# Will this change to a Trainium2 kernel pass its check?

The kernel runs 3 model parts in a row (pythia, gemma, granited) on the 8 cores of one Trainium2 chip. It is written with Tile and Bass and kept as a source tree under src/, which a build step joins into one file. The check builds it, runs it in the instruction-level simulator with the race detector on, and compares the outputs with a reference. The source before the change passes.

## The change

~~~diff
--- a/src/common/columns.py
+++ b/src/common/columns.py
@@ -3,37 +3,31 @@
 from src.common.order import run_script
 from src.common.sums import add_on_dve, add_on_pe
 class Columns:
-    def __init__(self, layer, window, plan, got, residual, output, late, stored_by_all):
-        self.L, self.window, self.plan, self.got, self.residual = layer, window, plan, got, residual
-        self.output, self.stored_by_all = output, stored_by_all
-        widths = [c for regions in plan for region in regions for c in region]
-        self.late = len(widths) - late
+    def __init__(self, layer, window, plan, got, residual, output, late, by_all):
+        self.L, self.window, self.got, self.residual, self.output = layer, window, got, residual, output
+        widths = [c for _, _, split in plan for c in split]
         self.pitch = 2 * CORES * max(widths)
         self.rooms = [max(widths[n::2]) for n in range(2)]
-        self.count, self.last = 0, []
+        self.chunks = []
+        for n, (i, f0, split) in enumerate(plan):
+            region = Region(self, i, f0, sum(split) * CORES, n >= len(plan) - by_all)
+            for k, c in enumerate(split):
+                count = len(self.chunks)
+                self.chunks.append(Chunk(region, count, sum(split[:k]), c, count >= len(widths) - late))
     @staticmethod
     def arrivals(plan):
-        return sum(1 + len(region) for regions in plan for region in regions)
-    def run_tile(self, i, script, matmuls, others):
-        chunks, f0 = [], 0
-        for split in self.plan[i]:
-            region = Region(self, i, f0, sum(split) * CORES)
-            for k, c in enumerate(split):
-                chunks.append(Chunk(region, self.count, sum(split[:k]), c, self.count >= self.late))
-                self.count += 1
-            f0 += region.width
-        of = lambda k: chunks[k : k + 1] if k >= 0 else self.last
+        return sum(1 + len(split) for _, _, split in plan)
+    def run(self, script, matmuls, others):
         run_script(script, {
-            "m": lambda k: [matmuls(chunk) for chunk in of(k)],
-            "s": lambda k: [chunk.scatter() for chunk in of(k)],
-            "r": lambda k: [chunk.reduce() for chunk in of(k)],
-            "g": lambda k: [chunk.region.gather() for chunk in of(k)],
+            "m": lambda k: matmuls(self.chunks[k]),
+            "s": lambda k: self.chunks[k].scatter(),
+            "r": lambda k: self.chunks[k].reduce(),
+            "g": lambda k: self.chunks[k].region.gather(),
             **others,
         })
-        self.last = chunks[-1:]
 class Region:
-    def __init__(self, columns, i, f0, width):
-        self.columns, self.i, self.f0, self.width = columns, i, f0, width
+    def __init__(self, columns, i, f0, width, by_all):
+        self.columns, self.i, self.f0, self.width, self.by_all = columns, i, f0, width, by_all
         self.c, self.slot = width // CORES, f0 // CORES
         self.got, self.every = columns.got[:, i, f0 : f0 + width], columns.output.tile[:, i, f0 : f0 + width]
         self.mine = None
@@ -41,19 +35,19 @@
         columns, c = self.columns, self.c
         columns.window.gather(self.every.rearrange("p (r c) -> p r c", c=c), self.mine[:, 0:c], GATHER)
         where = slice(self.i * P, (self.i + 1) * P), slice(self.f0, self.f0 + self.width)
-        by_all = self.i == len(columns.plan) - 1 and self.f0 >= columns.stored_by_all
-        columns.window.behind_arrival(columns.output.store(where, self.every, by_all))
+        columns.window.behind_arrival(columns.output.store(where, self.every, self.by_all))
 class Chunk:
     def __init__(self, region, n, at, c, late):
         self.region, self.n, self.at, self.c, self.late = region, n, at, c, late
         self.width = c * CORES
         self.got = region.got[:, at * CORES : at * CORES + self.width].rearrange("p (r c) -> p r c", c=c)
-    def of_weight(self, w, f, width):
+    def of_weight(self, w, first, f, width):
         r = self.region
+        f0 = r.f0 - first
         if self.c == r.c:
-            return w[:, r.f0 + f : r.f0 + f + width]
+            return w[:, f0 + f : f0 + f + width]
         ranks = slice(f // self.c, (f + width) // self.c)
-        return w[:, r.f0 : r.f0 + r.width].rearrange("p (r c) -> p r c", c=r.c)[:, ranks, self.at : self.at + self.c]
+        return w[:, f0 : f0 + r.width].rearrange("p (r c) -> p r c", c=r.c)[:, ranks, self.at : self.at + self.c]
     def place_part(self):
         columns = self.region.columns
         self.part = columns.L.place("part", [P, self.width], BF16, self.n % 3 * columns.pitch)
--- a/src/gemma/plan.py
+++ b/src/gemma/plan.py
@@ -15,7 +15,7 @@
     "tables": area(166.25, 3.25, "p_out", "g_late"),
     "x_rows": area(169.5, 2.25, "p_out", "g_late"),
     "sums": area(171.75, 2.75, "p_out", "r2e"),
-    "w_gu0": area(0, 27, "g_attn", "r0c"),
+    "w_gu0": area(0, 27, "p_outb", "r0c"),
     "recv_o": area(27, 18, "g_attn", "g_mid"),
     "part_o": area(45, 9, "g_attn", "g_mid"),
     "xT": area(57.5, 13.5, "g_attn", "g_k"),
--- a/src/gemma/stage_attention.py
+++ b/src/gemma/stage_attention.py
@@ -66,6 +66,5 @@
     L.qT = L.place("qT", [P, 2, NCH, TC], BF16)
     L.kT = L.place("kT", [P, 2, NCH, TC], BF16)
     L.kv_mine = L.place("kv_mine", [P, NCH, 2, TC], BF16)
-    L.loads.until("gate_up00")
     run_script(STEPS, {**TABLE, **others, "open_end": open_first}, L, nc=L.nc)
 
--- a/src/pythia/loads.py
+++ b/src/pythia/loads.py
@@ -2,6 +2,7 @@
 from src.common.stream import Load
 from src.common.weights import Weight, by_partition
 from src.pythia.config import D, FC, HW, K, KT, MIX_TILES, MT, NT, Q, V
+from src.pythia.plan import SPLIT
 HALVES = ((0, KT // 2), (KT // 2, KT))
 UP_CUTS = tuple((k, k + 4) for k in range(0, KT, 4))
 DOWN_CUTS = tuple((m, m + 2) for m in range(0, MT, 2))
@@ -39,9 +40,14 @@
         L.w_up.load(by_partition(L.ins["w_up"])),
     ]
 def late_loads(L):
-    w_o = L.tile("w_o", [P, 3, D], BF16, "w_o")
-    L.w_down = Weight(L, "w_down", D, DOWN_CUTS)
-    down = L.w_down.load(by_partition(L.ins["w_down"]))
-    moves = [(w_o[0 : r1 - r0, n, :], L.ins["w_o"][r0:r1, :]) for n, (r0, r1) in enumerate(MIX_TILES)]
-    return [Load("late", [w_o, *down.tiles], moves + down.moves)]
+    L.w_down, L.w_o = [], []
+    for half in range(2):
+        cols = slice(half * SPLIT, (half + 1) * SPLIT)
+        w_o = L.tile(f"w_o{half}", [P, 3, SPLIT], BF16, f"w_o{half}")
+        w_down = Weight(L, f"w_down{half}", SPLIT, DOWN_CUTS)
+        L.w_o.append(w_o)
+        L.w_down.append(w_down)
+        down = w_down.load(by_partition(L.ins["w_down"])[:, :, cols])
+        moves = [(w_o[0 : r1 - r0, n, :], L.ins["w_o"][r0:r1, cols]) for n, (r0, r1) in enumerate(MIX_TILES)]
+        yield Load(f"late{half}", [w_o, *down.tiles], moves + down.moves)
 
--- a/src/pythia/plan.py
+++ b/src/pythia/plan.py
@@ -15,17 +15,19 @@
     "prob": area(165, 8, "p_attn", "p_up"),
     "pt": area(173, 4, "p_attn", "p_up"),
     "qkt": area(177, 8, "p_norm", "p_up"),
-    "mixt": area(185, 3, "p_attn", "p_out"),
+    "mixt": area(185, 3, "p_attn", "p_outb"),
     "mix": area(188, 1.25, "p_attn", "p_up"),
     "tables": area(189.25, 3.75, "p_norm", "p_up"),
-    "small": area(193, 13.75, "p_norm", "p_out"),
-    "w_down": area(0, 50, "p_up", "p_out"),
-    "w_o": area(127.5, 15, "p_up", "p_out"),
-    "hid": area(142.5, 10, "p_up", "p_out"),
-    "xbs": area(50, 5, "p_out"),
-    "xs": area(55, 2.5, "p_out"),
-    "got": area(57.5, 20, "p_out"),
-    "part": area(174.5, 10.5, "p_out"),
+    "small": area(193, 13.75, "p_norm", "p_outb"),
+    "w_down0": area(0, 25, "p_up", "p_out"),
+    "w_o0": area(25, 7.5, "p_up", "p_out"),
+    "w_down1": area(32.5, 25, "p_up", "p_outb"),
+    "w_o1": area(127.5, 7.5, "p_up", "p_outb"),
+    "hid": area(142.5, 10, "p_up", "p_outb"),
+    "xbs": area(135, 5, "p_out", "p_outb"),
+    "xs": area(140, 2.5, "p_out", "p_outb"),
+    "got": area(57.5, 20, "p_out", "p_outb"),
+    "part": area(174.5, 7.5, "p_out", "p_outb"),
     "warming": banks(7, 1, "p_norm"),
     "vectors": banks(0, 1, "p_norm"),
     "angles": banks(4, 1, "p_norm"),
@@ -36,9 +38,11 @@
     "scores": banks(0, 8, "p_attn", "p_up"),
     "mixed": banks(0, 3, "p_attn", "p_up"),
     "up": banks(0, 2, "p_up"),
-    "summed": banks(0, 8, "p_out"),
+    "summed": banks(0, 8, "p_out", "p_outb"),
 }
 SCORES, MIXED = (0, 1, 4, 4), (0, 0, 2, 2)
-CHUNKS = (((224,), (96,)),) * (NT - 1) + (((96,), (112, 64), (32, 16)),)
-WINDOWS = {"out_window": Spec({"got": ("got", [P, NT, D])}, Columns.arrivals(CHUNKS))}
+SPLIT = D // 2
+REGIONS = [(i, 0, (160,)) for i in range(NT)] + [(i, SPLIT, (160,)) for i in range(NT - 1)]
+REGIONS += [(NT - 1, SPLIT, (96,)), (NT - 1, SPLIT + 768, (48, 16))]
+WINDOWS = {"out_window": Spec({"got": ("got", [P, NT, D])}, Columns.arrivals(REGIONS))}
 
--- a/src/pythia/stage_attention.py
+++ b/src/pythia/stage_attention.py
@@ -26,7 +26,7 @@
     run_script(BESIDE_QKV, {**TABLE, "n": mlp_norm}, L, bulk=qkv_woven(L))
 def run_up(L):
     L.copy = L.nc.vector.tensor_copy
-    L.stream.follow("pythia", late_loads(L)).until("late")
+    L.stream.follow("pythia", late_loads(L)).until("late1")
     alloc_hid(L)
     run_script(BESIDE_UP, TABLE, L, bulk=up_woven(L))
     up_alone(L)
--- a/src/pythia/stage_out.py
+++ b/src/pythia/stage_out.py
@@ -4,10 +4,10 @@
 from src.common.names import ALU, BF16, CORES, F32, P
 from src.common.pe import accumulate
 from src.pythia.config import D, HW, MIX_TILES, NT
-from src.pythia.plan import CHUNKS
-SCRIPT = "m0 s0 r-1 g-1 m1 s1 r0 g0"
-LAST_SCRIPT = (
-    "m0 s0 r-1 g-1 m1 s1 r0 g0 m2 s2 r1 m3 s3 m4 s4 tx00 tx01 xe00 xe01 r2 g2 tx02 xe02 k0 r3 v0 r4 g4 qa0"
+from src.pythia.plan import REGIONS, SPLIT
+SCRIPT = (
+    "m0 s0 gain m1 s1 r0 g0 m2 s2 r1 g1 m3 half s3 r2 g2 m4 s4 r3 g3 m5 s5 r4 g4 m6 s6 r5 g5 m7 s7 r6 g6 m8 s8 m9 s9 "
+    "tx00 tx01 xe00 xe01 r7 g7 tx02 xe02 k0 r8 v0 r9 g9 qa0"
 )
 def load_residual(L):
     nc, ins = L.nc, L.ins
@@ -18,35 +18,33 @@
     xbs = L.tile("xbs", [P, NT, HW], F32, "xbs")
     bias = L.small("bias_s", [P, HW], F32)
     for tiles in (slice(0, NT - 1), slice(NT - 1, NT)):
-        at = f0 = 0
-        for c in map(sum, CHUNKS[tiles][0]):
+        for _, f0, split in [region for region in REGIONS if region[0] == tiles.start]:
+            c, at = sum(split), f0 // CORES
             cols = bass.ds(pid * c + f0, c)
             L.stream.load(nc.sync, xs[:, tiles, at : at + c], x[:, tiles, cols])
             for n, name in enumerate(("b_o", "b_down")):
                 L.stream.load(nc.sync, bs[:, n, at : at + c], ins[name][cols].partition_broadcast(P))
-            at, f0 = at + c, f0 + c * CORES
         nc.gpsimd.tensor_tensor(out=bias[:], in0=bs[:, 0, :], in1=bs[:, 1, :], op=ALU.add)
         for t in range(NT)[tiles]:
             nc.gpsimd.tensor_tensor(out=xbs[:, t, :], in0=xs[:, t, :], in1=bias[:], op=ALU.add)
 def begin(L):
     L.y = Output.place(L, "y0", [P, NT, D])
     L.open_window("out_window", L.y.tile)
-    L.columns = Columns(L, L.out_window, CHUNKS, L.got, L.xbs, L.y, late=3, stored_by_all=768)
+    L.columns = Columns(L, L.out_window, REGIONS, L.got, L.xbs, L.y, late=3, by_all=2)
     L.next_bank = 2
-def run_tile(L, i, others):
-    L.columns.run_tile(i, SCRIPT if i < NT - 1 else LAST_SCRIPT, lambda chunk: chunk_matmuls(L, chunk), others)
+def run(L, others):
+    L.columns.run(SCRIPT, lambda chunk: chunk_matmuls(L, chunk), others)
 def chunk_matmuls(L, chunk):
-    tok = slice(chunk.region.i * P, (chunk.region.i + 1) * P)
-    part = chunk.place_part()
+    r = chunk.region
+    tok, half = slice(r.i * P, (r.i + 1) * P), r.f0 // SPLIT
+    part, w_o, w_down = chunk.place_part(), L.w_o[half], L.w_down[half]
     w = max(w for w in range(1, 513) if chunk.width % w == 0)
     for f in range(0, chunk.width, w):
         ps = L.bank("summed", (P, w), n=L.next_bank % 8)
         L.next_bank += 1
-        pairs = [
-            (L.mixt[0 : r1 - r0, j, tok], chunk.of_weight(L.w_o[0 : r1 - r0, j, :], f, w))
-            for j, (r0, r1) in enumerate(MIX_TILES)
-        ]
-        pairs += [(hid[:, m_, tok], chunk.of_weight(L.w_down[m], f, w)) for m, (hid, m_) in enumerate(L.hid)]
+        of = lambda rows: chunk.of_weight(rows, half * SPLIT, f, w)
+        pairs = [(L.mixt[0 : r1 - r0, j, tok], of(w_o[0 : r1 - r0, j, :])) for j, (r0, r1) in enumerate(MIX_TILES)]
+        pairs += [(hid[:, m_, tok], of(w_down[m])) for m, (hid, m_) in enumerate(L.hid)]
         accumulate(L.nc, ps[:], pairs)
         L.nc.scalar.copy(part[:, f : f + w], ps[:])
 
--- a/src/schedule.py
+++ b/src/schedule.py
@@ -9,15 +9,17 @@
 from src.pythia import stage_attention as pythia_attention
 from src.pythia import stage_norm as pythia_norm
 from src.pythia import stage_out as pythia_out
-from src.pythia.config import NT
 from src.pythia.plan import WINDOWS
-STAGES = "p_norm p_attn p_up p_out g_attn g_k g_o g_mid g_late g_d0 g_d1 g_d2 g_d3 g_rows".split()
+STAGES = "p_norm p_attn p_up p_out p_outb g_attn g_k g_o g_mid g_late g_d0 g_d1 g_d2 g_d3 g_rows".split()
 STAGES += [f"r{l}{part}" for l in range(3) for part in "abcde"]
 SHARED = {
     "consts": area(206.75, 1, "p_norm", "r2e"),
     "y0": area(77.5, 20, "p_out", "g_attn"),
     "y1": area(161.5, 4.5, "g_late", "r0a"),
 }
+def half(program, gemma):
+    program.arena.enter("p_outb")
+    gemma.loads.until("gate_up00")
 def run(program):
     enter = program.arena.enter
     pythia, gemma, granited = Layer(program, "pythia", WINDOWS), Gemma(program), Granited(program)
@@ -31,11 +33,9 @@
     gemma.load_early()
     pythia_out.begin(pythia)
     gemma.build_early()
-    first = gemma_attention.first_steps(gemma, pythia.y)
-    for i in range(NT):
-        pythia_out.run_tile(pythia, i, first)
-        if i == 0:
-            spread_gain_a(gemma)
+    pythia_out.run(pythia, {
+        **gemma_attention.first_steps(gemma, pythia.y), "gain": lambda: spread_gain_a(gemma), "half": lambda: half(program, gemma),
+    })
     enter("g_attn")
     gemma_attention.run(gemma, {"early": lambda L: granited.load_early()})
     enter("g_d0")
~~~

## Review

No result has been printed yet; the change splits the Pythia output stage into two column halves, adds stage p_outb and moves several areas. Which stages and areas does src/pythia/plan.py give before the change, and which neighbours share their bytes?

~~~text
$ cat -n src/pythia/plan.py | sed -n '1,60p'
1	from src.common.arena import area, banks
2	from src.common.columns import Columns
3	from src.common.exchange import Spec
4	from src.common.names import P
5	from src.pythia.config import D, NT
6	AREAS = {
7	    "w_qkv": area(0, 37.5, "p_norm", "p_attn"),
8	    "ha": area(37.5, 20, "p_norm", "p_attn"),
9	    "w_up": area(57.5, 50, "p_norm", "p_up"),
10	    "hm": area(107.5, 20, "p_norm", "p_up"),
11	    "x": area(127.5, 20, "p_norm"),
12	    "xn": area(147.5, 10, "p_norm"),
13	    "qkv": area(157.5, 7.5, "p_norm", "p_up"),
14	    "rows": area(165, 7.5, "p_norm"),
15	    "prob": area(165, 8, "p_attn", "p_up"),
16	    "pt": area(173, 4, "p_attn", "p_up"),
17	    "qkt": area(177, 8, "p_norm", "p_up"),
18	    "mixt": area(185, 3, "p_attn", "p_out"),
19	    "mix": area(188, 1.25, "p_attn", "p_up"),
20	    "tables": area(189.25, 3.75, "p_norm", "p_up"),
21	    "small": area(193, 13.75, "p_norm", "p_out"),
22	    "w_down": area(0, 50, "p_up", "p_out"),
23	    "w_o": area(127.5, 15, "p_up", "p_out"),
24	    "hid": area(142.5, 10, "p_up", "p_out"),
25	    "xbs": area(50, 5, "p_out"),
26	    "xs": area(55, 2.5, "p_out"),
27	    "got": area(57.5, 20, "p_out"),
28	    "part": area(174.5, 10.5, "p_out"),
29	    "warming": banks(7, 1, "p_norm"),
30	    "vectors": banks(0, 1, "p_norm"),
31	    "angles": banks(4, 1, "p_norm"),
32	    "biases": banks(6, 2, "p_norm"),
33	    "x_turned": banks(4, 3, "p_norm"),
34	    "proj": banks(0, 8, "p_norm", "p_attn"),
35	    "turned": banks(3, 1, "p_norm", "p_up"),
36	    "scores": banks(0, 8, "p_attn", "p_up"),
37	    "mixed": banks(0, 3, "p_attn", "p_up"),
38	    "up": banks(0, 2, "p_up"),
39	    "summed": banks(0, 8, "p_out"),
40	}
41	SCORES, MIXED = (0, 1, 4, 4), (0, 0, 2, 2)
42	CHUNKS = (((224,), (96,)),) * (NT - 1) + (((96,), (112, 64), (32, 16)),)
43	WINDOWS = {"out_window": Spec({"got": ("got", [P, NT, D])}, Columns.arrivals(CHUNKS))}
~~~

The change also lets w_gu0 of Gemma start at p_outb instead of g_attn. Which areas does src/gemma/plan.py place, and at which offsets and stages do they overlap the Pythia areas?

~~~text
$ cat -n src/gemma/plan.py | sed -n '1,80p'
1	from src.common.arena import area, banks
2	from src.common.exchange import Spec
3	from src.common.names import CORES, P
4	from src.gemma.config import DS, NCH, TC
5	AREAS = {
6	    "w_k": area(97.5, 4.5, "p_out", "g_k"),
7	    "w_v": area(102, 4.5, "p_out", "g_k"),
8	    "w_q": area(106.5, 9, "p_out", "g_k"),
9	    "w_o": area(115.5, 9, "p_out", "g_mid"),
10	    "rotary": area(124.5, 2, "p_out", "g_mid"),
11	    "gain_row": area(152.5, 4.5, "p_out", "g_attn"),
12	    "gain_a": area(157, 4.5, "p_out", "g_k"),
13	    "kv_all": area(161.5, 4, "p_out", "g_o"),
14	    "mask": area(165.5, 0.75, "p_out", "g_o"),
15	    "tables": area(166.25, 3.25, "p_out", "g_late"),
16	    "x_rows": area(169.5, 2.25, "p_out", "g_late"),
17	    "sums": area(171.75, 2.75, "p_out", "r2e"),
18	    "w_gu0": area(0, 27, "g_attn", "r0c"),
19	    "recv_o": area(27, 18, "g_attn", "g_mid"),
20	    "part_o": area(45, 9, "g_attn", "g_mid"),
21	    "xT": area(57.5, 13.5, "g_attn", "g_k"),
22	    "qT": area(71, 2, "g_attn", "g_o"),
23	    "kT": area(73, 2, "g_attn", "g_o"),
24	    "kv_mine": area(75, 2, "g_attn", "g_o"),
25	    "h2T0": area(127.5, 4.5, "g_attn", "g_late"),
26	    "h2T": area(132, 13.5, "g_attn", "r1e"),
27	    "a_work": area(174.5, 14, "g_attn", "g_late"),
28	    "q_work": area(193, 4, "g_attn", "g_o"),
29	    "junk": area(147.5, 5, "g_attn"),
30	    "xT_first": area(188.5, 4.5, "p_out", "g_attn"),
31	    "small": area(198.5, 8.25, "g_attn", "r2e"),
32	    "w_gu1a": area(77.5, 13.5, "g_k", "r1c"),
33	    "w_gu1b": area(91, 13.5, "g_o", "r1c"),
34	    "w_gu2a": area(57.5, 13.5, "g_o", "r1e"),
35	    "w_gu2b": area(104.5, 10.5, "g_o", "r1e"),
36	    "w_gu2c": area(147.5, 3, "g_o", "r1e"),
37	    "act0": area(145.5, 1, "g_mid", "g_late"),
38	    "act1": area(145.5, 1.5, "g_rows", "r1e"),
39	    "hid0": area(54.25, 2.25, "g_mid", "g_d3"),
40	    "hid1": area(47.5, 6.75, "g_rows", "r2e"),
41	    "w_down00": area(150.5, 10.25, "g_o", "g_d0"),
42	    "w_down01": area(115.5, 10.25, "g_late", "g_d1"),
43	    "w_down02": area(27, 10.25, "g_late", "g_d2"),
44	    "w_down03": area(37.25, 10.25, "g_late", "g_d3"),
45	    "w_down10": area(77.5, 10.25, "r1d", "r2e"),
46	    "w_down11": area(57.5, 10.25, "r2a", "r2e"),
47	    "w_down12": area(104.5, 10.25, "r2a", "r2e"),
48	    "w_down13": area(132, 10.25, "r2a", "r2e"),
49	    "recv0": area(188.5, 4.5, "g_late", "r2e"),
50	    "recv1": area(87.75, 4.5, "r1d", "r2e"),
51	    "recv2": area(92.25, 4.5, "r1d", "r2e"),
52	    "recv3": area(96.75, 4.5, "r1d", "r2e"),
53	    "part": area(193, 4.5, "g_d0", "r2e"),
54	    "o_mine": area(174.5, 2.25, "g_d0", "r2e"),
55	    "work": area(176.75, 3.5, "g_d0", "r2e"),
56	    "rows2": area(142.25, 4.5, "r2c", "r2e"),
57	    "rows3": area(161.5, 4.5, "r2c", "r2e"),
58	    "acc": banks(0, 4, "p_out", "g_late"),
59	    "turned": banks(4, 2, "p_out", "g_late"),
60	    "short": banks(6, 2, "p_out", "g_late"),
61	    "acc_beside": banks(0, 2, "g_d0", "r2e"),
62	    "turned_beside": banks(2, 1, "g_d0", "r2e"),
63	    "short_beside": banks(3, 1, "g_d0", "r2e"),
64	}
65	GATE_UP = (
66	    ((0, 18, "w_gu0"),), ((0, 9, "w_gu1a"), (9, 18, "w_gu1b")),
67	    ((0, 9, "w_gu2a"), (9, 16, "w_gu2b"), (16, 18, "w_gu2c")),
68	)
69	SCRATCH = {
70	    "junk": {"junk": 1}, "q_work": {"by_cos": 1, "by_sin": 1, "rotated": 4},
71	    "a_work": {
72	        "s": 2, "prob": 2, "probT": 2, "mix_mine": 2, "yg": 2, "junk_y": 1, "h2": 1, "h2_left": 1, "x1t": 3,
73	        "neg_max": 3, "sums": 3, "inv": 3, "st": 4, "su": 4, "r1": 4, "r2": 4,
74	    },
75	}
76	WINDOWS = {
77	    "pair": Spec({
78	        "kv_all": ("kv_all", [P, NCH, 2, 2, TC]),
79	        "x_rows": ("x_rows", [P, NCH, DS]),
80	    }, arrivals=2 * NCH, counted=True),
~~~

The plans put w_gu0 at 0 for 27, over the new w_down0 (0, 25) and w_o0 (25, 7.5), which end with p_out; xbs and xs move to 135 and 140. How do chunks take parts, received slots and sums in src/common/columns.py?

~~~text
$ cat -n src/common/columns.py | sed -n '1,77p'
1	from src.common.exchange import GATHER, SCATTER
2	from src.common.names import ALU, BF16, CORES, F32, P
3	from src.common.order import run_script
4	from src.common.sums import add_on_dve, add_on_pe
5	class Columns:
6	    def __init__(self, layer, window, plan, got, residual, output, late, stored_by_all):
7	        self.L, self.window, self.plan, self.got, self.residual = layer, window, plan, got, residual
8	        self.output, self.stored_by_all = output, stored_by_all
9	        widths = [c for regions in plan for region in regions for c in region]
10	        self.late = len(widths) - late
11	        self.pitch = 2 * CORES * max(widths)
12	        self.rooms = [max(widths[n::2]) for n in range(2)]
13	        self.count, self.last = 0, []
14	    @staticmethod
15	    def arrivals(plan):
16	        return sum(1 + len(region) for regions in plan for region in regions)
17	    def run_tile(self, i, script, matmuls, others):
18	        chunks, f0 = [], 0
19	        for split in self.plan[i]:
20	            region = Region(self, i, f0, sum(split) * CORES)
21	            for k, c in enumerate(split):
22	                chunks.append(Chunk(region, self.count, sum(split[:k]), c, self.count >= self.late))
23	                self.count += 1
24	            f0 += region.width
25	        of = lambda k: chunks[k : k + 1] if k >= 0 else self.last
26	        run_script(script, {
27	            "m": lambda k: [matmuls(chunk) for chunk in of(k)],
28	            "s": lambda k: [chunk.scatter() for chunk in of(k)],
29	            "r": lambda k: [chunk.reduce() for chunk in of(k)],
30	            "g": lambda k: [chunk.region.gather() for chunk in of(k)],
31	            **others,
32	        })
33	        self.last = chunks[-1:]
34	class Region:
35	    def __init__(self, columns, i, f0, width):
36	        self.columns, self.i, self.f0, self.width = columns, i, f0, width
37	        self.c, self.slot = width // CORES, f0 // CORES
38	        self.got, self.every = columns.got[:, i, f0 : f0 + width], columns.output.tile[:, i, f0 : f0 + width]
39	        self.mine = None
40	    def gather(self):
41	        columns, c = self.columns, self.c
42	        columns.window.gather(self.every.rearrange("p (r c) -> p r c", c=c), self.mine[:, 0:c], GATHER)
43	        where = slice(self.i * P, (self.i + 1) * P), slice(self.f0, self.f0 + self.width)
44	        by_all = self.i == len(columns.plan) - 1 and self.f0 >= columns.stored_by_all
45	        columns.window.behind_arrival(columns.output.store(where, self.every, by_all))
46	class Chunk:
47	    def __init__(self, region, n, at, c, late):
48	        self.region, self.n, self.at, self.c, self.late = region, n, at, c, late
49	        self.width = c * CORES
50	        self.got = region.got[:, at * CORES : at * CORES + self.width].rearrange("p (r c) -> p r c", c=c)
51	    def of_weight(self, w, f, width):
52	        r = self.region
53	        if self.c == r.c:
54	            return w[:, r.f0 + f : r.f0 + f + width]
55	        ranks = slice(f // self.c, (f + width) // self.c)
56	        return w[:, r.f0 : r.f0 + r.width].rearrange("p (r c) -> p r c", c=r.c)[:, ranks, self.at : self.at + self.c]
57	    def place_part(self):
58	        columns = self.region.columns
59	        self.part = columns.L.place("part", [P, self.width], BF16, self.n % 3 * columns.pitch)
60	        return self.part
61	    def scatter(self):
62	        src = self.part[:].rearrange("p (s c) -> p s c", c=self.c)
63	        self.region.columns.window.scatter(self.got, src, SCATTER)
64	    def reduce(self):
65	        r, columns, c = self.region, self.region.columns, self.c
66	        L, nc = columns.L, columns.L.nc
67	        if self.late:
68	            total = L.bank("summed", (P, c), n=self.n % 8)[:]
69	            add_on_pe(nc, total, [L.ident[:]] * CORES, self.got)
70	        else:
71	            scratch = L.small(f"scratch{self.n % 2}", [P, 4, columns.rooms[self.n % 2]], F32)[:, :, 0:c]
72	            total, first = add_on_dve(nc, scratch, self.got)
73	            columns.window.behind_arrival(first)
74	        if r.mine is None:
75	            r.mine = L.small(f"mine{self.n % 3}", [P, columns.residual.shape[-1]], BF16)
76	        residual = columns.residual[:, r.i, r.slot + self.at : r.slot + self.at + c]
77	        nc.vector.tensor_tensor(out=r.mine[:, self.at : self.at + c], in0=total, in1=residual, op=ALU.add)
~~~

The plans show areas bounded by first and last stage names. What does src/common/arena.py check when a stage is entered, and how does it hand old bytes to a new tile?

~~~text
$ cat -n src/common/arena.py | sed -n '1,80p'
1	from itertools import combinations
2	from typing import NamedTuple
3	import concourse.bass as bass
4	from src.common.names import F32, P, size_of
5	KB = 1024
6	SBUF_BYTES = 831 * 256
7	BANK = 2048
8	PSUM_BYTES = 8 * BANK
9	DMA_ALIGN = 256
10	class Area(NamedTuple):
11	    start: int
12	    size: int
13	    first: str
14	    last: str
15	    banks: bool = False
16	    def meets(self, other):
17	        return self.start < other.start + other.size and other.start < self.start + self.size
18	def area(start_kb, size_kb, first, last=None):
19	    return Area(int(start_kb * KB), int(size_kb * KB), first, last or first)
20	def banks(start, count, first, last=None):
21	    return Area(start * BANK, count * BANK, first, last or first, banks=True)
22	class Arena:
23	    def __init__(self, tc, stages, plans):
24	        self.tc, self.order = tc, {stage: n for n, stage in enumerate(stages)}
25	        self.areas = {(owner, name): a for owner, plan in plans.items() for name, a in plan.items()}
26	        self.now, self.stage = 0, stages[0]
27	        self.check()
28	    def check(self):
29	        for who, a in self.areas.items():
30	            assert a.start + a.size <= (PSUM_BYTES if a.banks else SBUF_BYTES), f"area {who} ends too high"
31	        sbuf = {who: a for who, a in self.areas.items() if not a.banks}
32	        for (x, a), (y, b) in combinations(sbuf.items(), 2):
33	            together = self.order[a.first] <= self.order[b.last] and self.order[b.first] <= self.order[a.last]
34	            assert not (together and a.meets(b)), (
35	                f"areas {x} and {y} are live together and share bytes; free then: "
36	                + str(self.free(max(a.first, b.first, key=self.order.get)))
37	            )
38	    def free(self, stage):
39	        n, at, gaps = self.order[stage], 0, []
40	        live = [a for a in self.areas.values() if not a.banks and self.order[a.first] <= n <= self.order[a.last]]
41	        for a in sorted(live) + [Area(SBUF_BYTES, 0, stage, stage)]:
42	            if a.start > at:
43	                gaps.append((at / KB, (a.start - at) / KB))
44	            at = max(at, a.start + a.size)
45	        return gaps
46	    def __enter__(self):
47	        self._sb = self.tc.tile_pool(name="arena", bufs=1)
48	        self._ps = self.tc.tile_pool(name="banks", bufs=1, space=bass.MemoryType.PSUM)
49	        self.sb, self.ps = self._sb.__enter__(), self._ps.__enter__()
50	        return self
51	    def __exit__(self, *args):
52	        self._ps.__exit__(*args)
53	        self._sb.__exit__(*args)
54	    def enter(self, stage):
55	        assert self.order[stage] >= self.now, stage
56	        self.now, self.stage = self.order[stage], stage
57	    def tile(self, owner, name, shape, dtype, at, bufs):
58	        a = self.areas[owner, name]
59	        assert self.order[a.first] <= self.now <= self.order[a.last], f"{owner}'s area {name} is not live"
60	        slot = -(-size_of(shape, dtype) // BANK) * BANK if a.banks else size_of(shape, dtype)
61	        assert at + bufs * slot <= a.size, f"{owner}'s area {name} is too small"
62	        place = f"{owner}_{name}_{at}"
63	        pool = self.ps if a.banks else self.sb
64	        return pool.tile(list(shape), dtype, name=place, tag=place, bufs=bufs, offset=a.start + at)
65	class Places:
66	    def __init__(self, arena, owner):
67	        self.arena, self.owner, self.shelves = arena, owner, {}
68	    def place(self, area, shape, dtype, at=0, bufs=1):
69	        assert at % 32 == 0, (area, at)
70	        return self.arena.tile(self.owner, area, shape, dtype, at, bufs)
71	    def bank(self, area, shape=(P, 512), dtype=F32, n=0):
72	        return self.arena.tile(self.owner, area, shape, dtype, n * BANK, 1)
73	    def ring(self, area, shape, dtype=F32):
74	        return self.arena.tile(self.owner, area, shape, dtype, 0, self.arena.areas[self.owner, area].size // BANK)
75	    def shelf(self, area):
76	        if area not in self.shelves:
77	            self.shelves[area] = Shelf(self, area)
78	        return self.shelves[area]
79	class Shelf:
80	    def __init__(self, places, area):
~~~

src/pythia/plan.py line 3 imports from src/common/exchange.py, which holds Spec used for out_window. How are arrivals counted, and which waits guard scatter and gather?

~~~text
$ cat -n src/common/exchange.py | sed -n '1,80p'
1	from typing import NamedTuple
2	import concourse.bass as bass
3	from concourse.libnrt import PhysicalAddress, get_dma_mask_from_physical, logical_to_physical_core_id
4	from src.common.names import CORES, ENG, GROUP
5	from src.common.order import no_dep
6	GATHER = "R p f -> S p R f"
7	SCATTER = "R p S f -> S p R f"
8	RING = 64
9	IN_FLIGHT = 6
10	DMA_ENGINES = 16
11	class Spec(NamedTuple):
12	    buffers: dict
13	    arrivals: int
14	    counted: bool = False
15	    @property
16	    def slots(self):
17	        return self.arrivals + (IN_FLIGHT if self.counted else 0)
18	class Exchange:
19	    def __init__(self, tc):
20	        self.tc, self.nc = tc, tc.nc
21	        self.sent = []
22	        self.seen = []
23	        self.windows = 0
24	    def open(self, name, buffers, slots, counted=False):
25	        self.windows += 1
26	        return Window(self, name, buffers, slots, counted)
27	    def settle(self, left=0):
28	        while len(self.sent) > left:
29	            self.wait_sent(0)
30	    def settle_key(self, key):
31	        for i in reversed(range(len(self.sent))):
32	            if self.sent[i][4] == key:
33	                self.wait_sent(i)
34	    def wait_sent(self, i):
35	        window, slot, n, source, _ = self.sent.pop(i)
36	        window.cc.wait_inc(slot, n, acquire_for_writing=[source], block_collective=True)
37	        window.free_sent.append(slot)
38	class Window:
39	    def __init__(self, exchange, name, buffers, slots, counted):
40	        self.exchange, self.counted = exchange, counted
41	        every = [b[:] for b in buffers]
42	        sems = RING if exchange.windows == 1 else slots
43	        with exchange.tc.collective(replica_groups=GROUP, sems=sems, shared_outs=every, stream=name) as cc:
44	            cc.wait_entry_barrier(synchronizes=every)
45	        self.cc, self.free, self.free_sent = cc, list(cc.sems)[-slots:], []
46	    def slot(self):
47	        return self.free.pop(0)
48	    def sent_slot(self):
49	        if not self.counted:
50	            return None
51	        self.exchange.settle(IN_FLIGHT - 1)
52	        return self.free_sent.pop() if self.free_sent else self.slot()
53	    def gather(self, out, in_, pattern, key=None, **sizes):
54	        self._broadcast("repeat", out, in_, pattern, key, sizes)
55	    def scatter(self, out, in_, pattern, key=None, **sizes):
56	        self._broadcast("rearrange", out, in_, pattern, key, sizes)
57	    def _broadcast(self, form, out, in_, pattern, key, sizes):
58	        sent, recv = self.sent_slot(), self.slot()
59	        inc = self.cc.remote_dma_broadcast_einops(
60	            out, in_, remote_sem=recv, local_sem=sent, sizes=sizes or None, **{form: pattern}
61	        )
62	        self.exchange.seen.append(self.cc.wait_inc(recv, inc, acquire=[out]).ins)
63	        if self.counted:
64	            n = self.exchange.nc.gpsimd.remote_dma_broadcast_local_sem_inc
65	            self.exchange.sent.append((self, sent, n, in_, key))
66	        else:
67	            self.exchange.seen.append(self.cc.last_trigger.ins)
68	    def send(self, moves_of, engines, out, source, arrivals, key=None):
69	        sent, recv = self.sent_slot(), self.slot()
70	        ends = set()
71	        for arm in self.exchange.tc.SwitchCoreId([ENG.Pool], n=128):
72	            rank = arm.logical % CORES
73	            moves = moves_of(rank)
74	            self.cc.remote_dma_fused(transfers_to(arm, moves, recv.sem, engines), local_sem=sent)
75	            ends.add(len(moves) * engines)
76	            if arrivals(rank):
77	                self.cc.wait_inc(recv, arrivals(rank), acquire=[out])
78	        (end,) = ends
79	        self.exchange.sent.append((self, sent, end, source, key))
80	    def to_pair(self, halves, mine):
~~~

schedule.py enters g_attn after the last tile; the new plan has ten chunks, and the reductions of the last three (r7, r8, r9) stand among tx, xe, k0, v0 and qa0. How do these steps take the output y?

~~~text
$ cat -n src/gemma/stage_attention.py | sed -n '1,70p'
1	from src.common.names import BF16, P
2	from src.common.order import run_script
3	from src.gemma import attention, oproj, qkv
4	from src.gemma import stage_up as up
5	from src.gemma.config import MJ, NCH, TC
6	from src.gemma.stage_down import open_first
7	from src.gemma.tables import add_one_to_gains, alloc_rows, take_x_rows
8	TABLE = {
9	    "sq": qkv.step_sq, "rs": qkv.step_rs, "rp": qkv.step_rp, "tx": qkv.step_tx, "xe": qkv.step_xe, "k": qkv.step_k,
10	    "v": qkv.step_v, "kve": qkv.step_kve, "kvx": qkv.step_kvx, "rk": qkv.step_rk, "qa": qkv.step_qa,
11	    "q": qkv.step_q, "rq": qkv.step_rq, "tk": qkv.step_tk, "tq": qkv.step_tq, "ke": qkv.step_ke, "qe": qkv.step_qe,
12	    "s": attention.step_s, "th": attention.step_th, "mm": attention.step_mm, "ex": attention.step_ex,
13	    "pn": attention.step_pn, "tp": attention.step_tp, "pe": attention.step_pe, "a": attention.step_a,
14	    "me": attention.step_me, "o": oproj.step_o, "od": oproj.step_od, "oc": oproj.step_oc, "px": oproj.step_px,
15	    "ap": oproj.step_ap, "ya": oproj.step_ya, "yg": oproj.step_yg, "ts": oproj.step_ts, "ra": oproj.step_ra,
16	    "rb": oproj.step_rb, "x1": oproj.step_x1, "yc": oproj.step_yc, "tz": oproj.step_tz, "rc": oproj.step_rc,
17	    "rd": oproj.step_rd, "h": oproj.step_h, "th2": oproj.step_th2, "he": oproj.step_he, "hx": oproj.step_hx,
18	    "w": up.step_w, "u": up.step_u, "g": up.step_g, "gm": up.step_gm,
19	    "add_one_to_gains": add_one_to_gains, "take_x_rows": take_x_rows, "rows": lambda L: L.open_window("rows"),
20	}
21	STEPS = """
22	sq0 rs0 rp0 kve0 kvx0 tx10 sq1 tx11 xe10 xe11 tx12 rs1
23	xe12 rp1 k1 q0 v1 rq0 qa1 kve1 rk0 kvx1 take_x_rows rows sq2 tx20 tx21 xe20 tx22 q1 xe22 xe21 tq0 tk0 qe0 qa2 ke0
24	rq1 s0 k2 th0 mm0 ex0 tx30 sq3 v2 pn0 rs2 xe30 rp2 tp0 tx31 q2 xe31 pe0 rs3 rk1 kve2 a0 tx32
25	kvx2 me0 tq1 o00 qe1 o01 od00 o02 oc01 o03 od02 tk1 oc03 o04 ke1 o05 xe32 px00 rp3 o06 oc05 s1
26	od06 o07 th1 od04 k3 oc07 mm1 px01 enter_k ex1 v3 pn1 rq2 qa3 kve3 kvx3 add_one_to_gains rk2 tq2 tp1 q3 pe1 qe2 tk2 a1
27	ke2 rq3 me1 enter_o s2 o10 th2 o11 ap0 oc11 mm2 od10 ex2 tq3 o12 o13 ya0 od12 qe3 pn2 ts0 oc13 yg0 o14
28	o15 ra0 tp2 rk3 rb0 oc15 o16 o17 px10 oc17 x10 pe2 tk3 od14 yc0 a2 od16 me2 tz0 ke3 px11 o20 rc0
29	s3 rd0 od20 o21 o22 h0 oc21 o23 th3 o24 th20 mm3 o25 he0 od24 ex3 hx0 pn3 tp3 o26 pe3 od26 oc23
30	o27 oc25 a3 oc27 ap1 me3 px21 o30 ya1 o31 oc31 ts1 o32 ra1 yg1 o33 rb1 od22 oc33 x11 px20 o34
31	o35 od30 yc1 od32 tz1 px30 enter_mid w0 load_third rc1 rd1 h1 g0 oc35 th21 u0 he1 hx1 gm0 o36 od36 ap2 ya2 ts2 o37 ra2
32	w1 rb2 oc37 od34 yg2 px31 x12 yc2 tz2 g1 u1 rc2 rd2 h2 gm1 w2 th22 g2 he2 hx2 u2 gm2 ap3 enter_late ya3 ts3
33	w3 g3 ra3 yg3 rb3 x13 u3 gm3 yc3 tz3 w4 g4 rc3 rd3 h3 u4 gm4 th23 w5 he3 g5 hx3 open_end early u5 gm5 w6 g6 u6 gm6
34	w7 g7 u7 gm7 w8 g8 u8 gm8
35	"""
36	def enter_k(L):
37	    L.exchange.settle_key("x_rows")
38	    L.arena.enter("g_k")
39	    L.loads.until("gate_up10")
40	def enter_o(L):
41	    L.arena.enter("g_o")
42	    L.loads.until("gate_up11")
43	def load_third(L):
44	    section = L.loads.until("gate_up20")
45	    L.stream.hold_section(section, L.h2_arrived, "leave the DMA engines to the exchanges of the first chunk")
46	    for key in ("gate_up21", "gate_up22", "w_down00"):
47	        L.loads.until(key)
48	def enter_mid(L):
49	    L.arena.enter("g_mid")
50	    L.hid = {0: L.place("hid0", [P, MJ, 1, TC], BF16)}
51	def enter_late(L):
52	    for c in (2, 3):
53	        L.exchange.settle_key(("part_o", c))
54	    L.arena.enter("g_late")
55	    for key in ("w_down01", "w_down02", "w_down03"):
56	        L.loads.until(key)
57	TABLE.update({
58	    "enter_k": enter_k, "enter_o": enter_o, "enter_mid": enter_mid, "load_third": load_third, "enter_late": enter_late,
59	})
60	def first_steps(L, y0):
61	    L.x = y0
62	    step = lambda do: lambda *numbers: do(L, *numbers)
63	    return {name: step(TABLE[name]) for name in ("tx", "xe", "k", "v", "qa")}
64	def run(L, others):
65	    alloc_rows(L)
66	    L.qT = L.place("qT", [P, 2, NCH, TC], BF16)
67	    L.kT = L.place("kT", [P, 2, NCH, TC], BF16)
68	    L.kv_mine = L.place("kv_mine", [P, NCH, 2, TC], BF16)
69	    L.loads.until("gate_up00")
70	    run_script(STEPS, {**TABLE, **others, "open_end": open_first}, L, nc=L.nc)
~~~

columns.py line 68 gives late sums bank n % 8, so r7, r8 and r9 take banks 7, 0 and 1, while k0 and v0 stand between them and are evicted only by kve0 of STEPS. Which banks do k0, v0 and qa0 take, and who reads them?

~~~text
$ cat -n src/gemma/qkv.py | sed -n '1,65p'
1	from src.common.attention import rotate as turn
2	from src.common.names import ACTF, ALU, BF16, F32, P
3	from src.common.norms import inverse_root_pool, mean_plus_eps, square_sum
4	from src.common.pe import accumulate, transposes
5	from src.gemma.config import D, EPS, KD, TC
6	from src.gemma.tables import rotary
7	def step_sq(L, c):
8	    junk = L.scratch("junk", [P, D], BF16)
9	    square_sum(L.nc, junk[:], L.x.tile[:, c, 0:D], L.ss_x[:, c : c + 1])
10	def step_rs(L, c):
11	    mean_plus_eps(L.nc, L.r_x[:, c : c + 1], L.ss_x[:, c : c + 1], D, EPS)
12	def step_rp(L, c):
13	    r = L.r_x[:, c : c + 1]
14	    inverse_root_pool(L.nc, r, r, L.consts.columns[-0.5][:])
15	def step_tx(L, c, g):
16	    tp = L.ps_x[c, g] = L.turned([P, 6, TC])
17	    x = L.x.tile[:, c, 0:D].rearrange("t (p k) -> t k p", k=KD)
18	    transposes(L.nc, [(tp[:, i, :], x[:, 6 * g + i, :]) for i in range(6)], L.ident[:])
19	def step_xe(L, c, g):
20	    if c not in L.xT:
21	        L.xT[c] = L.place("xT", [P, KD, TC], BF16, bufs=3) if c else L.place("xT_first", [P, KD, TC], BF16)
22	    ks = slice(6 * g, 6 * g + 6)
23	    L.nc.vector.tensor_tensor(L.xT[c][:, ks, :], L.ps_x[c, g][:], L.gain_a[:, ks, :], ALU.mult)
24	def project(L, ps, c, w, first=0, end=KD):
25	    pairs = [(L.xT[c][:, k, :], w[k]) for k in range(first, end)]
26	    accumulate(L.nc, ps, pairs, start=(first == 0), stop=(end == KD))
27	def step_k(L, c):
28	    L.ps_kv[c] = L.acc([P, 2, P])
29	    project(L, L.ps_kv[c][:, 0, :], c, L.w_k)
30	def step_v(L, c):
31	    project(L, L.ps_kv[c][:, 1, :], c, L.w_v)
32	def step_kve(L, c):
33	    L.nc.scalar.activation(L.kv_mine[:, c], L.ps_kv[c][:], ACTF.Copy, scale=L.r_x[:, c : c + 1])
34	def step_kvx(L, c):
35	    halves = L.kv_all[:, c].rearrange("p h m f -> p h (m f)")
36	    L.pair.to_pair(halves, L.kv_mine[:, c].rearrange("p m f -> p (m f)"))
37	def rotate(L, c, who, multiply):
38	    by = []
39	    for i, tag in enumerate(("by_cos", "by_sin")):
40	        by.append(L.scratch(tag, [P, 2, P], F32))
41	        multiply(by[i][:], rotary(L, i, c).unsqueeze(1).to_broadcast([P, 2, P]))
42	    rot = L.rotated[who, c] = L.scratch("rotated", [P, 2, P], BF16)
43	    turn(L.nc, *([t[:, half] for half in range(2)] for t in (rot, *by)))
44	def step_rk(L, c):
45	    rotate(L, c, "k", lambda out, table: L.nc.vector.tensor_tensor(
46	        out, L.kv_all[:, c, :, 0, :], table, ALU.mult))
47	def step_qa(L, c):
48	    L.ps_q[c] = L.acc([P, 2, P])
49	    project(L, L.ps_q[c][:], c, L.w_q, end=KD // 2)
50	def step_q(L, c):
51	    project(L, L.ps_q[c][:], c, L.w_q, first=KD // 2)
52	def step_rq(L, c):
53	    rotate(L, c, "q", lambda out, table: L.nc.vector.scalar_tensor_tensor(
54	        out, L.ps_q[c][:], L.r_x[:, c : c + 1], table, ALU.mult, ALU.mult))
55	def transpose_rotated(L, c, who):
56	    tp = L.ps_rot[who, c] = L.turned([P, 2, TC])
57	    transposes(L.nc, [(tp[:, half, :], L.rotated[who, c][:, half, :]) for half in range(2)], L.ident[:])
58	def step_tk(L, c):
59	    transpose_rotated(L, c, "k")
60	def step_tq(L, c):
61	    transpose_rotated(L, c, "q")
62	def step_ke(L, c):
63	    L.nc.vector.tensor_copy(L.kT[:, :, c, :], L.ps_rot["k", c][:])
64	def step_qe(L, c):
65	    L.nc.scalar.copy(L.qT[:, :, c, :], L.ps_rot["q", c][:])
~~~

src/gemma/plan.py lines 58 to 60 give acc banks 0 to 3, turned 4 and 5, short 6 and 7, shared with summed. Which lines of src place rings or single banks, so that the ring position at k0 can be counted?

~~~text
$ grep -rnE '\.ring\(|\.bank\(|def (acc|short|turned|bank)|"(acc|short|turned)"' src
src/pythia/norm.py:40:    c, tp = slice(i * P, (i + 1) * P), L.bank("x_turned", (P, 8, P), BF16, n)
src/pythia/stage_out.py:43:        ps = L.bank("summed", (P, w), n=L.next_bank % 8)
src/pythia/tables.py:24:    ps = L.bank("vectors", (P, KT, 4))
src/pythia/tables.py:32:        ps = L.bank("biases", (P, 3, HALF), n=1 - half)
src/pythia/tables.py:37:    ps = L.bank("angles", (P, RH, 9))
src/pythia/mlp.py:17:        ps = L.bank("up", n=m % 2)
src/pythia/mlp.py:23:    banks = [L.bank("up", n=n) for n in range(2)]
src/pythia/plan.py:35:    "turned": banks(3, 1, "p_norm", "p_up"),
src/pythia/stage_attention.py:13:        ps = [qkv.bank(L, at) for at in banks]
src/pythia/attention.py:7:    qkv, tq = L.qkv, L.bank("turned", (P, 8, P), BF16)
src/pythia/attention.py:14:    s = L.bank("scores", (P, NH, n if i < 2 else 512), n=SCORES[i])
src/pythia/attention.py:38:    tp = L.bank("turned", (P, 8, P), BF16)
src/pythia/attention.py:46:        L.t[f"o{i}"] = L.bank("mixed", (P, NH, HD), n=MIXED[i])
src/pythia/attention.py:61:    mix, tm = L.t[f"mix{i}"], L.bank("turned", (P, 3, P), BF16)
src/pythia/stage_norm.py:24:    bank = L.bank("warming")
src/pythia/stage_norm.py:46:    ps = [qkv.bank(L, 0), qkv.bank(L, 1)]
src/pythia/stage_norm.py:60:        full, ps = ps, [qkv.bank(L, at) for at in banks]
src/pythia/qkv.py:4:def bank(L, at):
src/pythia/qkv.py:5:    return L.bank("proj", (P, HW), n=at)
src/gemma/layer.py:19:    def acc(self, shape):
src/gemma/layer.py:20:        return self.ring("acc" + self.beside, shape, F32)
src/gemma/layer.py:21:    def turned(self, shape, dtype=BF16):
src/gemma/layer.py:22:        return self.ring("turned" + self.beside, shape, dtype)
src/gemma/layer.py:23:    def short(self, shape):
src/gemma/layer.py:24:        return self.ring("short" + self.beside, shape, F32)
src/gemma/plan.py:58:    "acc": banks(0, 4, "p_out", "g_late"),
src/gemma/plan.py:59:    "turned": banks(4, 2, "p_out", "g_late"),
src/gemma/plan.py:60:    "short": banks(6, 2, "p_out", "g_late"),
src/common/arena.py:20:def banks(start, count, first, last=None):
src/common/arena.py:71:    def bank(self, area, shape=(P, 512), dtype=F32, n=0):
src/common/columns.py:68:            total = L.bank("summed", (P, c), n=self.n % 8)[:]
src/common/pe.py:9:def accumulate(nc, out, pairs, start=True, stop=True):
src/granited/layer.py:12:        return self.ring("products", [P, 512], F32)
src/granited/project.py:13:        ps = L.ring("keys", [128, 4, 16, 8], BF16)
src/granited/loads.py:25:def short_runs(moves):
src/granited/stage_decoder.py:53:            "w": lambda *digits: L.consts.warm_up(L.bank("warming"), int("".join(map(str, digits)))),
src/granited/stage_decoder.py:68:        ps = L.ring("products", [B, 128], BF16)
~~~

qkv.py line 28 takes acc at k0, and lines 31 and 33 use the same tile in v0 and kve0; line 48 takes another at qa0. Does any other step of src take acc before k0, so that k0 would not start in bank 0?

~~~text
$ grep -rnE '\.acc\(|\.short\(|\.turned\(' src
src/gemma/tables.py:11:    ps, raw = L.short([P, KD, 1]), L.shelf("tables").tile("ga_raw", [P, KD], BF16)
src/gemma/attention.py:10:    ps = L.ps_s[c] = L.short([P, 3, TC])
src/gemma/attention.py:38:    tp = L.ps_p[c] = L.turned([P, 3, TC])
src/gemma/attention.py:46:    ps = L.ps_o[c] = L.short([P, 2, TC])
src/gemma/stage_down.py:15:    ps = L.acc([P, DS])
src/gemma/stage_down.py:25:    L.ps_y2[c] = L.short([P, DS])
src/gemma/qkv.py:16:    tp = L.ps_x[c, g] = L.turned([P, 6, TC])
src/gemma/qkv.py:28:    L.ps_kv[c] = L.acc([P, 2, P])
src/gemma/qkv.py:48:    L.ps_q[c] = L.acc([P, 2, P])
src/gemma/qkv.py:56:    tp = L.ps_rot[who, c] = L.turned([P, 2, TC])
src/gemma/stage_up.py:13:        L.ps_u[late, j, m] = L.acc([P, CHUNKS[late], TC])
src/gemma/oproj.py:8:    ps = L.ps_y[c, b] = L.acc([P, DS])
src/gemma/oproj.py:25:    total = L.turned([P, 1], F32)
src/gemma/oproj.py:33:    L.ps_sum[c] = L.short([P, DS])
src/gemma/oproj.py:77:    tp = L.ps_h[c] = L.turned([P, 2, P])
src/gemma/oproj.py:79:    left = L.ps_left[c] = L.short([P, 2, ROWS])
~~~

arena.py line 64 relies on pool.tile with bufs and offset. What do the docs say on a tile that is still used after another tile has been placed on its bytes or slot?

~~~text
$ grep -rnE 'deadlock|overlap|same offset|explicit offset|stale|offset=' docs
(library or docs, not printed)
~~~

In src, k0 (qkv.py line 28) is the first acc of the run. The docs grep pointed to 02-tile.md lines 29 and 48 on hand-placed tiles that overlap. What follows when an older tile is accessed after a newer one has written its bytes?

~~~text
$ cat -n docs/trainium-docs/programming-models/02-tile.md | sed -n '24,84p'
(library or docs, not printed)
~~~

For a tile placed with offset=, 02-tile.md (Tile offsets) has the first write wait for the last use of any tile that was written before on the same bytes, so bank 0 matters if k0 takes it. The ring of acc starts at bank 0 with four slots, by gemma/plan.py line 58 and arena.py lines 73 and 74. Does src/common/sums.py open its PSUM sum with a fresh start on the bank, so that r8 is a first write there?

~~~text
$ cat -n src/common/sums.py | sed -n '1,12p'
1	from src.common.names import ALU, CORES
2	from src.common.pe import accumulate
3	def add_on_dve(nc, scratch, parts):
4	    add = lambda out, a, b: nc.vector.tensor_tensor(out=out, in0=a, in1=b, op=ALU.add)
5	    first = add(scratch, parts[:, 0:4, :], parts[:, 4:8, :])
6	    add(scratch[:, 0:2, :], scratch[:, 0:2, :], scratch[:, 2:4, :])
7	    add(scratch[:, 0, :], scratch[:, 0, :], scratch[:, 1, :])
8	    return scratch[:, 0, :], first
9	def add_on_pe(nc, out, selections, parts, ranks=range(CORES)):
10	    ranks = list(ranks)
11	    pairs = [(selections[r], parts[:, r, :]) for r in ranks]
12	    accumulate(nc, out, pairs, start=(ranks[0] == 0), stop=(ranks[-1] == CORES - 1))
~~~

columns.py line 68 places a new tile for each late sum, and sums.py line 12 opens the sum in it, so the first matmul of r8 is that tile's first write. The lines read do not show which slot of the ring is taken first, so bank 0 for k0 stays likely. What does the check print: a cycle of waits around r8 and k0, or another outcome?

## Verdict

1. The change gives ten chunks in one script ending k0 r8 v0 r9 g9 qa0. By columns.py line 68 late sums use bank n % 8: r7 bank 7, r8 bank 0, r9 bank 1. Before, k = 2, 3, 4 were n = 8, 9, 10: bank 0 before k0, then banks 1 and 2.
2. k0 takes the first acc tile of the run (qkv.py line 28; the grep showed every acc call), a ring from bank 0 (gemma/plan.py line 58). v0 writes and kve0 reads the same tile later, kve0 only in STEPS.
3. 02-tile.md line 48 makes r8's first write wait for the last use of k0's tile. v0 stands behind r8 on PE and kve0 behind v0, so the waits likely close a cycle. The old order avoided bank 0 there. The ring's first slot was not shown; bank 0 is likely.
4. SBUF: w_gu0 0 to 27 meets w_down0 and w_o0, which end with p_out; m3, their last reader, precedes half. w_down1 starts at 32.5. part needs 3 * 2560 bytes = 7.5 KB, which fits.
5. Window slots: 10 scatters + 9 gathers = 19, equal to arrivals. Column slots 0, 160 and 256 match load_residual.
6. Open: late is split into two loads and gate_up00 moves earlier, and the source release of part and mine. They weigh less.

Forecast: deadlock.

## The check

~~~text
tile_stack_pythia_gemma_granited.py: 50 modules, 2472 lines
E   concourse.bass_interp.DeadlockException: Deadlock detected!
E   Tile pythia_summed_0_2124 (needed by I-2125, InstMatmult from src/common/pe.py:8) is waiting for a slot of tag 'pythia_summed_0' (without tag= or offset=, a tile's tag is its name) of pool 'banks' (bufs=1); live tiles on the bytes of that tag's free slots: gemma_acc_0_2105.
E   If tiles on the same bytes must be live at the same time, give one of them other bytes, for example with offset= or a larger ring window.
Core 0 deadlocked waiting for tile slot pythia_summed_0_2124 (space=PSUM, bytes=262144, tag=Some("pythia_summed_0_banks_98")) in I-2125
(cores stuck: [0]; every core's waits and its program are in check.log)
1 failed
~~~

## Finding the cause

The check stopped at the build: pythia_summed_0 finds gemma_acc_0 live on bank 0, which confirms r8 against k0. Do other modules of src use Columns or its late sums, so that another bank for them would reach further?

~~~text
$ grep -rnE 'Columns|self\.n % 8|next_bank|\.late\b|SCRIPT|r8 v0' src
src/pythia/stage_out.py:2:from src.common.columns import Columns
src/pythia/stage_out.py:8:SCRIPT = (
src/pythia/stage_out.py:10:    "tx00 tx01 xe00 xe01 r7 g7 tx02 xe02 k0 r8 v0 r9 g9 qa0"
src/pythia/stage_out.py:33:    L.columns = Columns(L, L.out_window, REGIONS, L.got, L.xbs, L.y, late=3, by_all=2)
src/pythia/stage_out.py:34:    L.next_bank = 2
src/pythia/stage_out.py:36:    L.columns.run(SCRIPT, lambda chunk: chunk_matmuls(L, chunk), others)
src/pythia/stage_out.py:43:        ps = L.bank("summed", (P, w), n=L.next_bank % 8)
src/pythia/stage_out.py:44:        L.next_bank += 1
src/pythia/plan.py:2:from src.common.columns import Columns
src/pythia/plan.py:47:WINDOWS = {"out_window": Spec({"got": ("got", [P, NT, D])}, Columns.arrivals(REGIONS))}
src/common/columns.py:5:class Columns:
src/common/columns.py:41:        self.region, self.n, self.at, self.c, self.late = region, n, at, c, late
src/common/columns.py:61:        if self.late:
src/common/columns.py:62:            total = L.bank("summed", (P, c), n=self.n % 8)[:]
~~~

The check's message names pythia_summed_0_2124 and gemma_acc_0_2105. Which instructions in check.log wait on these two tiles or on their release?

~~~text
$ grep -rnE 'gemma_acc_0_2105|pythia_summed_0_2124|waiting for' check.log
3:Core 0, ins I-2126, InstMatmult from src/common/pe.py:8 deadlocked waiting for instruction I-2125, InstMatmult from src/common/pe.py:8 to start in instruction I-2126
4:Core 0, ins I-2127, InstMatmult from src/common/pe.py:8 deadlocked waiting for instruction I-2126, InstMatmult from src/common/pe.py:8 to start in instruction I-2127
5:Core 0, ins I-2128, InstMatmult from src/common/pe.py:8 deadlocked waiting for instruction I-2127, InstMatmult from src/common/pe.py:8 to start in instruction I-2128
6:Core 0, ins I-2129, InstMatmult from src/common/pe.py:8 deadlocked waiting for instruction I-2128, InstMatmult from src/common/pe.py:8 to start in instruction I-2129
7:Core 0, ins I-2130, InstMatmult from src/common/pe.py:8 deadlocked waiting for instruction I-2129, InstMatmult from src/common/pe.py:8 to start in instruction I-2130
8:Core 0, ins I-2131, InstMatmult from src/common/pe.py:8 deadlocked waiting for instruction I-2130, InstMatmult from src/common/pe.py:8 to start in instruction I-2131
9:Core 0, ins I-2132, InstMatmult from src/common/pe.py:8 deadlocked waiting for instruction I-2131, InstMatmult from src/common/pe.py:8 to start in instruction I-2132
10:Core 0, ins I-2134, InstTensorTensor from src/common/columns.py:71 deadlocked waiting for instruction I-2132, InstMatmult from src/common/pe.py:8 to complete in instruction I-2134
11:Core 0, ins I-2135, InstMatmult from src/common/pe.py:8 deadlocked waiting for instruction I-2132, InstMatmult from src/common/pe.py:8 to start in instruction I-2135
12:Core 0, ins I-2136, InstMatmult from src/common/pe.py:8 deadlocked waiting for instruction I-2135, InstMatmult from src/common/pe.py:8 to start in instruction I-2136
13:Core 0, ins I-2137, InstMatmult from src/common/pe.py:8 deadlocked waiting for instruction I-2136, InstMatmult from src/common/pe.py:8 to start in instruction I-2137
14:Core 0, ins I-2138, InstMatmult from src/common/pe.py:8 deadlocked waiting for instruction I-2137, InstMatmult from src/common/pe.py:8 to start in instruction I-2138
15:Core 0, ins I-2139, InstMatmult from src/common/pe.py:8 deadlocked waiting for instruction I-2138, InstMatmult from src/common/pe.py:8 to start in instruction I-2139
16:Core 0, ins I-2140, InstMatmult from src/common/pe.py:8 deadlocked waiting for instruction I-2139, InstMatmult from src/common/pe.py:8 to start in instruction I-2140
17:Core 0, ins I-2141, InstMatmult from src/common/pe.py:8 deadlocked waiting for instruction I-2140, InstMatmult from src/common/pe.py:8 to start in instruction I-2141
18:Core 0, ins I-2142, InstMatmult from src/common/pe.py:8 deadlocked waiting for instruction I-2141, InstMatmult from src/common/pe.py:8 to start in instruction I-2142
19:Core 0, ins I-2143, InstMatmult from src/common/pe.py:8 deadlocked waiting for instruction I-2142, InstMatmult from src/common/pe.py:8 to start in instruction I-2143
[cut]
~~~

The grep in src showed one place that makes a Columns object, stage_out.py line 33. check.log lines 3 to 19 show matmuls behind I-2125 waiting and a columns.py:71 addition stuck. Does the check pass once the late sums of r7, r8 and r9 take banks 0, 1 and 2?

The build message names pythia_summed_0, needed by a matmul of pe.py line 8, and gemma_acc_0_2105, live on the same bank. columns.py line 62 gives late sum n bank n % 8. The change has ten chunks, so r8 takes bank 0; before it, r2 of the last tile was chunk 8 and stood ahead of k0. The new script in stage_out.py line 10 puts r8 after k0, whose acc tile is in bank 0. v0 writes that tile on PE behind r8, and kve0 reads it later in STEPS. r8 waits for the tile's last use, and v0 waits behind r8. With (n + 1) % 8, r7, r8 and r9 take banks 0, 1 and 2, the banks the three late sums had before the change.

~~~diff
--- a/src/common/columns.py
+++ b/src/common/columns.py
@@ -59,7 +59,7 @@
         r, columns, c = self.region, self.region.columns, self.c
         L, nc = columns.L, columns.L.nc
         if self.late:
-            total = L.bank("summed", (P, c), n=self.n % 8)[:]
+            total = L.bank("summed", (P, c), n=(self.n + 1) % 8)[:]
             add_on_pe(nc, total, [L.ident[:]] * CORES, self.got)
         else:
             scratch = L.small(f"scratch{self.n % 2}", [P, 4, columns.rooms[self.n % 2]], F32)[:, :, 0:c]
~~~

The build likely finds no cycle of waits, since bank 0 is used by r7 ahead of k0, and banks 1 and 2 serve r8 and r9 ahead of qa0. The run then likely passes; the open risks are the lanes of the earlier gate_up00 load and the reuse of part and mine.

~~~text
tile_stack_pythia_gemma_granited.py: 50 modules, 2472 lines
Relative error of output 0 in the simulator: 3.907e-03
Relative error of output 1 in the simulator: 6.517e-03
Relative error of output 2 in the simulator: 7.707e-03
1 passed
~~~

## Why

SCRIPT puts r8, the late sum of chunk 8, between k0 and v0, and src/common/columns.py gives it bank 8 % 8 = 0, where the acc tile of k0 is live. By 02-tile.md, when a tile is placed with offset=, its first write waits for the last use of each tile already written on the same bytes. Here v0, which also writes the acc tile, stands behind r8 on PE, and kve0 reads it later, in STEPS. The build deadlocked, naming pythia_summed_0 and the live gemma_acc_0. With (self.n + 1) % 8 as the one edit, the check passed.

In these runs, a late sum on bank 0 between k0 and v0 failed at the build, whereas the source before the change and the version that passed had their bank 0 late sum ahead of k0 and used banks 1 and 2 for the two after it.

Read before the verdict: src/pythia/plan.py:1-60, src/gemma/plan.py:1-80, src/common/columns.py:1-77, src/common/arena.py:1-80, src/common/exchange.py:1-80, src/gemma/stage_attention.py:1-70, src/gemma/qkv.py:1-65, docs/trainium-docs/programming-models/02-tile.md:24-84, src/common/sums.py:1-12.
